# Will this change to a Trainium2 kernel pass its check?

The kernel runs 3 model parts in a row (internlm, longf, tinymoe) on the 8 cores of one Trainium2 chip. It is written with Tile and Bass and kept as a source tree under src/, which a build step joins into one file. The check builds it, runs it in the instruction-level simulator with the race detector on, and compares the outputs with a reference. The source before the change passes.

## The change

~~~diff
--- a/src/score.py
+++ b/src/score.py
@@ -3,8 +3,8 @@
 q J10 J11 K0 J12 F2 S0 J13 R3
 J20 T0 J21 K1 V0 J22 F3 S1 J23 R4 C
 J30 T1 J31 K2 V1 J32 F4 S2 J33
-J40 T2 J41 K3 V2 J42 S3 J43 y3 O1 T3
-K4 V3 O2 O0 S4 O3
+J40 T2 J41 K3 V2 J42 S3 J43 y3 T3
+K4 V3 O1 O2 O0 S4 O3
 """
 CROSSING = """
 X0 P0 H0 X1 P1 H1 Q0 N y2
@@ -12,11 +12,12 @@
 LONGF = """
 X2 x1 U1@1 U2@1 U3@1 P2 H2 a0 n0 T4 a1 a2 V4 g0 g1
 n1 x2 E1@2 g2 g3 y2
-n2 n3 n4 n5 O4 B M w0 t0 v0 w1 X3 P3 H3 t1 v1
-n6 Q1 w2 x3 U4@3 U0@3 Y0@3 E2@3 w3 t2 v2 y4 t3 v3 W o0
+n2 n3 n4 n5 n6 O4 B M w0 Q1 y8
 """
 TINYMOE = """
-m0 m1 L0 m2 A0 Y1 Y2 L1 o1 D0 A1 E3 Y3 L2 o2 D1 A2 E4 Y4 D2
-u0 u1 u2 d0 d1 d2 d3 d4 d5 o3 L3 A3 D3 L4 A4 D4 Z0 o4 Z1 Z2
+m0 x3 U4@3 U0@3 Y0@3 E2@3 m1 L0 m2 A0
+t0 v0 w1 X3 P3 H3 t1 v1 w2 t2 v2 w3 Y1 t3 v3 Y2 W o0
+L1 D0 A1 E3 Y3 L2 o1 D1 A2 E4 Y4 D2 o2
+L3 A3 u0 u1 u2 D3 d0 d1 d2 d3 d4 d5 o3 L4 A4 D4 Z0 o4 Z1 Z2
 """
 
~~~

## Review

The change reorders step names in three strings of the kernel's schedule: O1 moves after V3, Q1 moves ahead of the long chain, y8 is new, and the steps w1 to w3, t, v, X3 and U4@3 move into TINYMOE. Which files make up src/, so that the steps behind these names can be found?

~~~text
$ wc -l src/*
    1 src/NAME
  206 src/build.py
   64 src/common/arena.py
   28 src/common/consts.py
   11 src/common/evac.py
   18 src/common/exchange.py
   11 src/common/memory.py
   46 src/common/norms.py
    9 src/common/order.py
   14 src/common/pe.py
   26 src/common/program.py
   12 src/common/softmax.py
   23 src/common/stream.py
   11 src/common/types.py
   34 src/internlm/attention.py
   13 src/internlm/config.py
   22 src/internlm/loads.py
   13 src/internlm/output.py
   39 src/internlm/plan.py
   37 src/internlm/qkv.py
   25 src/internlm/tokens.py
   57 src/longf/attention.py
   23 src/longf/config.py
   32 src/longf/loads.py
   61 src/longf/near.py
   48 src/longf/own.py
   71 src/longf/plan.py
   14 src/longf/qkv.py
   13 src/longf/tokens.py
   11 src/main.py
  159 src/schedule.py
   21 src/score.py
   10 src/tinymoe/config.py
   28 src/tinymoe/experts.py
   18 src/tinymoe/loads.py
   19 src/tinymoe/output.py
   42 src/tinymoe/plan.py
   28 src/tinymoe/tokens.py
 1318 total
~~~

The listing shows src/score.py of 21 lines and src/schedule.py of 159 lines. What do lines 80 to 159 of src/schedule.py bind to the step names?

~~~text
$ cat -n src/schedule.py | sed -n '80,159p'
80	            lambda: near.lift(k, p),
81	            lambda: near.begin_lower(k, p),
82	            lambda: near.lower(k, self.link, p),
83	            lambda: near.finish(k, p),
84	        )
85	        near_attention = (
86	            lambda: attention2.weigh(k, p, group),
87	            lambda: attention2.flip_weights(k, p, group),
88	            lambda: (attention2.mix_values(k, p, group, p.near_mix[:]), attention2.gather_near(self.link, p)),
89	        )
90	        own_steps = (
91	            lambda: attention2.scatter_own(self.link, p),
92	            lambda: own.project(k, p),
93	            lambda: own.gather_mid(k, self.link, p),
94	            lambda: own.scatter_parts(self.link, p),
95	            lambda: (own.finish(k, self.link, p), own.store_output(k, p)),
96	        )
97	        return {
98	            "x": lambda n: k.marks.mark(n),
99	            "C": lambda: k.consts.late(),
100	            "y": lambda n: keep_warm(k.nc, k.flips.take("warm", [P, 512], F32)[:], p.w_o[:, 0, 0:512], 2 * n),
101	            "N": lambda: near.constants(k, p),
102	            "g": lambda n: near.spread_norm(k, p, n),
103	            "X": flip_tokens,
104	            "P": lambda j: qkv2.project(k, p, j),
105	            "H": lambda j: qkv2.flip_heads(k, p, j),
106	            "Q": lambda n: (near_links, last_links)[n](),
107	            "q": lambda: self.load(loads2.head_loads(k, p, self.pool_core)),
108	            "b": lambda: self.load(loads2.bias_loads(k, p, self.core)),
109	            "r": lambda: self.load(loads2.row_loads(k, p)),
110	            "B": lambda: self.load(loads2.step_bias_loads(k, p)),
111	            "W": lambda: self.load(loads2.own_loads(k, p, self.core)),
112	            "w": lambda j: attention2.weigh(k, p, tile(j)),
113	            "t": lambda j: attention2.flip_weights(k, p, tile(j)),
114	            "v": lambda j: attention2.mix_values(k, p, tile(j), p.mix[:, j * 128 : (j + 1) * 128]),
115	            "a": lambda n: near_attention[n](),
116	            "n": lambda n: near_steps[n](),
117	            "o": lambda n: own_steps[n](),
118	            "u": lambda f: own.lift(k, p, f),
119	            "d": lambda s: own.lower(k, p, s),
120	        }
121	    def tinymoe(self):
122	        k, p = self.k, self.three
123	        rows = self.two.near_y[:]
124	        sums, hidden = {}, {}
125	        def lift(x):
126	            sums[x] = experts3.lift(k, p, x)
127	        def gate(x):
128	            hidden[x] = experts3.gate(k, p, x, sums[x])
129	        def lower(x):
130	            if x == 0:
131	                self.sums = experts3.output_banks(k)
132	            experts3.lower(k, p, x, hidden[x], self.sums)
133	        token_steps = (
134	            lambda: tokens3.flip_tokens(k, p, rows),
135	            lambda: tokens3.scales(k, p, rows),
136	            lambda: tokens3.factors(k, p),
137	        )
138	        last_steps = (
139	            lambda: (output3.partial(k, p, self.sums, rows), output3.scatter(self.link, p)),
140	            lambda: output3.gather(k, self.link, p),
141	            lambda: output3.store(k, p),
142	        )
143	        return {
144	            "M": lambda: self.load(loads3.small_loads(k, p)),
145	            "E": lambda x: self.load(loads3.lift_loads(k, p, x)),
146	            "Y": lambda x: self.load(loads3.lower_loads(k, p, x)),
147	            "m": lambda n: token_steps[n](),
148	            "L": lift,
149	            "A": gate,
150	            "D": lower,
151	            "Z": lambda n: last_steps[n](),
152	        }
153	def run(tc, ins, outs, stack):
154	    with tc.manual_schedule():
155	        s = Schedule(Program(tc, ins, outs, stack))
156	        s.begin()
157	        for words in (score.INTERNLM, score.CROSSING, score.LONGF, score.TINYMOE):
158	            s.play(words)
159	        s.links.close()
~~~

Hazards so far: memory of the tiles the moved steps take, exchange counts. Where does Plan2 place its tiles and in which phases?

~~~text
$ cat -n src/longf/plan.py | sed -n '1,71p'
1	from src.common.arena import D, Ring
2	from src.common.memory import BIASES, EARLY, GATHERED, LATE, WEIGHTS2, WORK, WORK_END, X_OWN, Y_ALL
3	from src.common.types import BF16, CORES, F32, P
4	from src.longf.config import HALF, HEADS, HIDDEN_STEPS, NEAR, NEAR_PARTS, NEAR_TILES, NORMS, OWN, QKV, ROWS, STEPS, TILES, TOKENS, WIDTH
5	class Plan:
6	    def __init__(self, k):
7	        a = k.arena
8	        s = k.area(WEIGHTS2, X_OWN)
9	        self.w_qkv = s.take("w2_qkv", [P, STEPS, QKV], BF16, "load-attn2")
10	        self.w_o = s.take("w2_o", [P, STEPS, WIDTH], BF16, "load-ffn2")
11	        self.w_up = s.take("w2_up", [P, STEPS, HIDDEN_STEPS * P], BF16, "load-ffn2")
12	        self.w_down = s.take("w2_down", [P, HIDDEN_STEPS, WIDTH], BF16, "load-ffn2")
13	        s = k.area(BIASES, WORK)
14	        self.rows = s.take("rows", [ROWS, WIDTH], BF16, "load-ffn2")
15	        self.b_up = s.take("b_up", [HIDDEN_STEPS, P], BF16, "load-ffn2")
16	        self._attention(k)
17	        self._near(k)
18	        self._own(k)
19	    def _attention(self, k):
20	        s = k.area(EARLY, LATE)
21	        self.weights = s.ring("weights2", [P, 3, P], BF16, 4, "attn2-crit2")
22	        self.weightsT = s.ring("weights2T", [P, 3, P], BF16, 4, "attn2-crit2")
23	        self.small = s.ring("small2", [P, 4, HEADS], F32, 4, "attn2-crit2")
24	        self.qkv = s.take("qkv2", [P, TILES, QKV], BF16, "attn2-crit2")
25	        self.qkT = s.take("qk2T", [P, 2, TOKENS], BF16, "attn2-crit2")
26	        s = k.area(WORK, WORK_END - 1760)
27	        self.mix = s.take("mix2", [P, TOKENS], BF16, "attn2-ffn2")
28	        self.mix_all = s.take("mix2_all", [P, CORES, OWN], BF16, "attn2-ffn2")
29	        self.near_wide = s.take("near_wide", [NEAR, WIDTH], BF16, "crit2")
30	        self.weighted, self.flipped = {}, {}
31	    def _near(self, k):
32	        s = k.area(LATE, LATE + 12_288)
33	        self.xT = s.ring("x2T", [P, STEPS, P], BF16, 2, "attn2")
34	        self.near_mix = s.take("near_mix", [P, NEAR], BF16, "attn2-crit2")
35	        self.near_mix_all = s.take("near_mix_all", [P, CORES, NEAR], BF16, "attn2-crit2")
36	        self.near_mask = s.take("near_mask", [NEAR, NEAR_TILES * P], BF16, "attn2-crit2")
37	        self.picks = [s.take("pick", [P, NEAR], BF16, "attn2-crit2") for _ in range(2)]
38	        self.near_hidden = s.take("near_hidden", [P, HIDDEN_STEPS, NEAR], BF16, "crit2")
39	        self.near_mid = s.take("near_mid", [NEAR, WIDTH], BF16, "crit2")
40	        self.near_midT = s.take("near_midT", [P, STEPS, NEAR], BF16, "crit2")
41	        self.near_part = [s.take("near_part", [NEAR, width], BF16, "crit2") for width in NEAR_PARTS]
42	        s = k.area(D + 1536, GATHERED)
43	        self.norms = s.take("norms", [P, len(NORMS), WIDTH], BF16, "attn2-ffn2")
44	        s = k.area(GATHERED, GATHERED + 12_288)
45	        self.near_parts = [s.take("near_parts", [NEAR, CORES, width], BF16, "attn2-crit2") for width in NEAR_PARTS]
46	        s = k.area(Y_ALL, Y_ALL + 4096)
47	        self.near_sum = s.take("near_sum", [NEAR, WIDTH], F32, "crit2")
48	        s = k.area(WORK_END - 1760, WORK_END)
49	        self.near_y = s.take("near_y", [NEAR, WIDTH], BF16, "crit2-out")
50	        self.scratch = s.ring("scratch2", [P, 24], F32, 2, "crit2-ffn2")
51	    def _own(self, k):
52	        s = k.area(Y_ALL + 12_288, BIASES)
53	        self.part = s.take("part2", [P, CORES, STEPS, OWN], BF16, "ffn2")
54	        self.mid = s.take("mid2", [P, HALF], BF16, "ffn2")
55	        self.midT = s.take("mid2T", [P, STEPS, OWN], BF16, "ffn2")
56	        s = k.area(X_OWN, Y_ALL)
57	        self.sum = s.take("sum2", [P, HALF], F32, "ffn2")
58	        self.total = s.take("total2", [P, STEPS, OWN], BF16, "ffn2")
59	        s = k.area(WEIGHTS2, WEIGHTS2 + 4608)
60	        self.hidden = s.take("hidden2", [P, HIDDEN_STEPS, TOKENS], BF16, "ffn2-out")
61	        self.wide = s.take("wide2", [P, HALF], BF16, "ffn2-out")
62	        self.y = s.take("y2", [P, HALF], BF16, "ffn2-out")
63	        s = k.area(GATHERED + 12_288, GATHERED + 20_480)
64	        self.midT_all = s.take("mid2T_all", [P, CORES, STEPS, OWN], BF16, "attn2-ffn2")
65	        self.x_own = s.take("x2_own", [P, HALF], BF16, "attn2-ffn2")
66	        self.biases = s.take("biases", [P, HIDDEN_STEPS + STEPS], BF16, "attn2-ffn2")
67	        self.eighth = s.take("b_down_eighth", [P, STEPS], F32, "attn2-ffn2")
68	        s = k.area(D + 28_672, D + 36_864)
69	        self.parts = s.take("parts2", [P, CORES, STEPS * OWN], BF16, "attn2-ffn2")
70	        self.x_rows = k.nc.dram_tensor("x2_rows", [TOKENS, WIDTH], BF16)
71	        self.y_rows = k.nc.dram_tensor("y2_rows", [TOKENS, WIDTH], BF16)
~~~

Where does Plan3 place the expert weights and its other tiles?

~~~text
$ cat -n src/tinymoe/plan.py | sed -n '1,42p'
1	from src.common.arena import A, B, C, D
2	from src.common.memory import GATHERED, WORK, WORK_END, Y_ALL
3	from src.common.types import BF16, CORES, F32, P
4	from src.tinymoe.config import COLUMNS, EXPERTS, HIDDEN, HIDDEN_STEPS, SOURCE_WIDTH, STEPS, TOKENS, WIDTH
5	MATRIX = 12_288
6	PLACES = (
7	    (A, "attn1-moe", A + 2 * MATRIX, "attn1-moe"),
8	    (B, "load-moe", B + 2 * MATRIX, "load-moe"),
9	    (C + MATRIX, "ffn2-moe", C, "moe"),
10	    (A, "moe2", A + 2 * MATRIX, "moe2"),
11	    (B, "moe2", B + 2 * MATRIX, "moe2"),
12	)
13	class Plan:
14	    def __init__(self, k):
15	        a = k.arena
16	        self.gate, self.up, self.down = [], [], []
17	        for lift, lift_life, lower, lower_life in PLACES:
18	            self.gate.append(a.sbuf("gate", [P, STEPS, HIDDEN], BF16, lift, lift_life))
19	            self.up.append(a.sbuf("up", [P, STEPS, HIDDEN], BF16, lift + MATRIX, lift_life))
20	            self.down.append(a.sbuf("down", [P, HIDDEN_STEPS, WIDTH], BF16, lower, lower_life))
21	        s = k.area(Y_ALL, Y_ALL + 12_288)
22	        self.hT = s.take("hT", [P, STEPS, TOKENS], BF16, "moe-moe2")
23	        self.root = s.take("root3", [P, TOKENS], F32, "moe-moe2")
24	        self.factor = s.take("factor", [P, EXPERTS, TOKENS], F32, "moe-moe2")
25	        self.gated = s.ring("gated", [P, HIDDEN_STEPS, TOKENS], F32, 2, "moe-moe2")
26	        self.lifted = s.ring("lifted", [P, HIDDEN_STEPS, TOKENS], F32, 2, "moe-moe2")
27	        self.hidden = s.ring("hidden3", [P, HIDDEN_STEPS, TOKENS], BF16, 2, "moe-moe2")
28	        s = k.area(WORK + 13_824, WORK_END - 1760)
29	        self.mean_square = s.take("mean_square3", [TOKENS, 1], F32, "moe")
30	        self.scale = s.take("scale3", [TOKENS, 1], F32, "moe")
31	        self.high = s.take("high", [TOKENS, 1], BF16, "moe")
32	        self.low = s.take("low", [TOKENS, 1], F32, "moe")
33	        self.scales = s.take("scales", [TOKENS, 2, TOKENS], BF16, "moe")
34	        self.junk = a.sbuf("junk3", [TOKENS, SOURCE_WIDTH], BF16, D, "moe")
35	        s = k.area(Y_ALL - 256, Y_ALL)
36	        self.gain = s.take("gain3", [P, STEPS // 2, 2], BF16, "attn2-moe2")
37	        self.gates = s.take("gates", [TOKENS, EXPERTS], BF16, "attn2-moe2")
38	        s = k.area(GATHERED, GATHERED + 12_288)
39	        self.parts = s.take("parts3", [TOKENS, CORES, COLUMNS], F32, "ffn2-out")
40	        self.y_all = s.take("y3_all", [TOKENS, CORES, COLUMNS], BF16, "ffn2-out")
41	        self.total = s.take("total3", [TOKENS, COLUMNS], BF16, "ffn2-out")
42	        self.part = a.sbuf("part3", [TOKENS, WIDTH], F32, C, "moe2-out")
~~~

Where does Plan1 place its tiles, and until which phase does each live?

~~~text
$ cat -n src/internlm/plan.py | sed -n '1,39p'
1	from src.common.arena import A, C, D, Ring
2	from src.common.memory import BIASES, GATHERED, WORK, WORK_END, X_OWN, Y_ALL
3	from src.common.types import BF16, CORES, F32, P
4	from src.internlm.config import CHUNKS, COLUMNS, HEAD, QUERIES, STEPS, TILES, TURNED, WEIGHTS, WIDTH
5	ORDER = (1, 2, 3, 4, 0)
6	class Plan:
7	    def __init__(self, k):
8	        a = k.arena
9	        tiles = range(TILES)
10	        self.x = [a.sbuf("x", [P, WIDTH], BF16, C + 4096 * i, "load-attn1") for i in tiles]
11	        size, at, self.w = STEPS // CHUNKS, C + 20_480, []
12	        for c in range(CHUNKS):
13	            self.w.append([])
14	            for name, width in WEIGHTS:
15	                self.w[c].append(a.sbuf(name, [P, size, width], BF16, at, "load-attn1"))
16	                at += size * width * 2
17	        self.xT = Ring(a, "xT", [P, STEPS, P], BF16, D, 2, "attn1")
18	        self.mix_all = [a.sbuf("mix_all", [P, CORES, QUERIES, P], BF16, GATHERED + 4096 * i, "load-proj1") for i in tiles]
19	        self.w_o = a.sbuf("w_o", [P, CORES, QUERIES, COLUMNS], BF16, D + 28_672, "load-proj1")
20	        self.y = Ring(a, "y", [P, COLUMNS], BF16, D, 3, "proj1-attn2")
21	        self.x_own = a.sbuf("x_own", [P, TILES, COLUMNS], BF16, X_OWN, "load-proj1")
22	        self.y_all = [a.sbuf("y_all", [P, CORES, COLUMNS], BF16, Y_ALL + 4096 * ORDER.index(i), "load-attn2") for i in tiles]
23	        self.junk = Ring(a, "junk", [P, WIDTH], BF16, A + 24_576, 1, "load")
24	        s = k.area(WORK, WORK_END)
25	        self.gain = s.take("gain", [P, STEPS], BF16, "load-attn1")
26	        self.cos = s.take("cos", [P, TILES, HEAD // 2], BF16, "load-attn1")
27	        self.sin = s.take("sin", [P, TILES, HEAD // 2], BF16, "load-attn1")
28	        self.root = s.take("root", [P, TILES], F32, "load-attn1")
29	        self.mean_square = s.take("mean_square", [P, TILES], F32, "load-attn1")
30	        self.raw = s.ring("raw", [P, TURNED, HEAD], BF16, 1, "attn1")
31	        self.qk = s.ring("qk", [P, TURNED, HEAD], BF16, 1, "attn1")
32	        self.part = s.ring("part", [P, 2, TURNED, HEAD], BF16, 1, "attn1")
33	        self.qkT = s.take("qkT", [P, TILES, TURNED, P], BF16, "attn1")
34	        self.v = s.take("v", [P, TILES, HEAD], BF16, "attn1")
35	        self.weights = s.ring("weights", [P, TILES, P], BF16, 2, "attn1")
36	        self.weightsT = s.ring("weightsT", [P, TILES, QUERIES, P], BF16, 1, "attn1")
37	        self.small = s.ring("small", [P, 4, QUERIES], F32, 4, "attn1")
38	        self.mix = s.ring("mix", [P, QUERIES, P], BF16, 3, "attn1")
39	        self.flipped, self.projected, self.heads, self.weighted = {}, {}, {}, {}
~~~

The plans show Plan3 puts hT, root3, factor and three rings at Y_ALL to Y_ALL+12,288, where Plan1 places y_all tiles, and junk3 at D. m0, m1, m2 and A0 now come before X3. Which y_all tile does X3 read?

~~~text
$ cat -n src/longf/tokens.py | sed -n '1,13p'
1	from src.common.evac import copy
2	from src.common.pe import cut, flip
3	from src.common.types import BF16, P
4	from src.longf.config import FIRST_TILE, SOURCE_CORES, STEPS
5	def rows_of(before, j):
6	    return before.y_all[FIRST_TILE + j][:, 0:SOURCE_CORES, :].rearrange("t r c -> t (r c)")
7	def keep_rows(k, plan, before, j):
8	    k.nc.sync.dma_start(out=plan.x_rows[j * P : (j + 1) * P, :], in_=rows_of(before, j))
9	def flip_tokens(k, plan, before, j):
10	    plan.flipped[j] = plan.xT.take()
11	    bank = k.flips.take("flip", [P, STEPS, P], BF16)
12	    flip(k.nc, bank, cut(rows_of(before, j)), k.consts.ident)
13	    copy(k.nc, "dve", plan.flipped[j][:], bank[:])
~~~

X3 reads y_all[FIRST_TILE + 3]. What does lift in experts.py read, and how does lower accumulate in the output banks?

~~~text
$ cat -n src/tinymoe/experts.py | sed -n '1,28p'
1	from src.common.pe import chain
2	from src.common.types import ALU, F32, FN, P
3	from src.tinymoe.config import BANK_COLUMNS, EXPERTS, HIDDEN_STEPS, STEPS, TOKENS, WIDTH
4	def lift(k, plan, x):
5	    sums = []
6	    for w in (plan.gate[x], plan.up[x]):
7	        bank = k.lifts.take("lift", [P, HIDDEN_STEPS, TOKENS], F32)
8	        for f in range(HIDDEN_STEPS):
9	            chain(k.nc, bank[:, f, :], [(w[:, s, f * P : (f + 1) * P], plan.hT[:, s, :]) for s in range(STEPS)])
10	        sums.append(bank)
11	    return sums
12	def gate(k, plan, x, sums):
13	    nc = k.nc
14	    gated, lifted, hidden = plan.gated.take(), plan.lifted.take(), plan.hidden.take()
15	    wide = [P, HIDDEN_STEPS, TOKENS]
16	    nc.vector.tensor_tensor(gated[:], sums[0][:], plan.root[:].unsqueeze(1).to_broadcast(wide), ALU.mult)
17	    nc.scalar.activation(gated[:], gated[:], FN.Silu)
18	    nc.vector.tensor_tensor(lifted[:], sums[1][:], plan.factor[:, x, :].unsqueeze(1).to_broadcast(wide), ALU.mult)
19	    nc.vector.tensor_tensor(hidden[:], gated[:], lifted[:], ALU.mult)
20	    return hidden
21	def lower(k, plan, x, hidden, sums):
22	    for f in range(HIDDEN_STEPS):
23	        for c, bank in enumerate(sums):
24	            columns = plan.down[x][:, f, c * BANK_COLUMNS : (c + 1) * BANK_COLUMNS]
25	            first, last = (x, f) == (0, 0), (x, f) == (EXPERTS - 1, HIDDEN_STEPS - 1)
26	            k.nc.tensor.matmul(bank[:], lhsT=hidden[:, f, :], rhs=columns, start=first, stop=last)
27	def output_banks(k):
28	    return [k.arena.psum("down3", [TOKENS, BANK_COLUMNS], F32, bank) for bank in (1, 6, 7)][: WIDTH // BANK_COLUMNS]
~~~

What are the values of the addresses in memory.py?

~~~text
$ grep -rnE '^[A-Za-z_0-9, ()]+ = .*' src/common/memory.py
3:WEIGHTS2 = CONSTANTS_END
4:X_OWN = WEIGHTS2 + 23_040
5:Y_ALL = X_OWN + 2560
6:BIASES = Y_ALL + 5 * 4096
7:WORK = BIASES + 1792
8:WORK_END = END
9:EARLY = C
10:LATE = C + 12_288
11:GATHERED = D + 8192
~~~

What do FIRST_TILE, NEAR, STEPS and the widths come to?

~~~text
$ cat -n src/longf/config.py | sed -n '1,23p'
1	TOKENS = 512
2	WIDTH = 768
3	TILES = TOKENS // 128
4	HEAD = 64
5	HEADS = 2
6	WORKERS = 6
7	STEPS = WIDTH // 128
8	QKV = 3 * HEADS * HEAD
9	HIDDEN = 3072
10	HIDDEN_STEPS = HIDDEN // 8 // 128
11	OWN = TOKENS // 8
12	HALF = WIDTH // 2
13	SCALE = 0.125
14	EPS = 1e-5
15	WINDOW = 128
16	FIRST_TILE = 1
17	SOURCE_CORES = 3
18	NEAR = 96
19	NEAR_TILES = 3
20	NEAR_PARTS = (512, 256)
21	NORMS = ("g_a", "b_a", "g_m", "b_m")
22	ROW_QKV, ROW_O, ROW_DOWN, ROW_NORMS = 0, 1, 2, 3
23	ROWS = ROW_NORMS + len(NORMS)
~~~

memory.py puts LATE at C + 12,288, the place of gate[2], loaded by E2@3, and of the x2T ring, written by X3; the old line 15 had X3 before E2@3, now it is after. What do the docs say of tiles that overlap by a fixed offset?

~~~text
$ grep -rnE 'overlap|offset=|stale|another tile|released' docs
(library or docs, not printed)
~~~

The docs listing pointed to 02-tile.md, line 48: a tile placed by hand gets waits on its first write. What does the section say of an older tile that is read after a newer one was written on its bytes?

~~~text
$ cat -n docs/trainium-docs/programming-models/02-tile.md | sed -n '44,64p'
(library or docs, not printed)
~~~

Which lines of the longf qkv step read plan.flipped?

~~~text
$ grep -rnE 'flipped|qkT\[|qkv\[' src/longf/qkv.py
9:    chain(k.nc, out[:], [bias, *((plan.flipped[j][:, s, :], plan.w_qkv[:, s, :]) for s in range(STEPS))])
10:    copy(k.nc, "act", plan.qkv[:, j, :], out[:])
13:    flip(k.nc, bank, [plan.qkv[:, j, n * WIDE : (n + 1) * WIDE] for n in range(2)], k.consts.ident)
14:    copy(k.nc, "dve", plan.qkT[:, :, j * P : (j + 1) * P], bank[:])
~~~

02-tile.md, lines 46 to 64, shows that the first write of an offset tile waits for the last use of tiles written earlier on its bytes. Does the check find the cycle between X3 and L2?

## Verdict

1. The change plays E2@3 before X3 P3 H3, and L2 after both. Before, X3 and P3 (score.py line 15) came before E2@3 (line 16).
2. gate[2] lies at C + 12,288 (tinymoe/plan.py line 9) and spans 12,288 bytes. LATE is C + 12,288 (memory.py line 10). The x2T ring starts there; its fourth take uses slot 3 % 2 = 1, bytes LATE + 1,536 to LATE + 3,072, inside gate[2].
3. Before, the E2 load waited for P3, the reader of x2T (longf/qkv.py line 9). Now the copy of X3 (longf/tokens.py line 13) is the later write on these bytes, and Tile makes it wait for the last use of gate[2], the matmuls of L2 (experts.py line 9).
4. P3 waits on the tensor engine for that copy, and L2 stands behind P3 on the same engine under manual_schedule. This cycle should fire: deadlock.
5. X3 reads y_all[4] at Y_ALL + 12,288, where the Plan3 area ends.
6. Open: the exchange semaphores after the move of Q1, the w_o rows for y8, and the move of O1. They weigh less than step 4.

Forecast: deadlock.

## The check

~~~text
tile_stack_internlm_longf_tinymoe.py: 36 modules, 1150 lines
E   concourse.bass_interp.DeadlockException: Deadlock detected!
E   Tile x2T_274_1662 (needed by I-1670, InstTensorCopy from src/common/evac.py:6) is waiting for a slot of tag 'x2T_274' (without tag= or offset=, a tile's tag is its name) of pool 'arena' (bufs=1); live tiles on the bytes of that tag's free slots: gate_82_196.
E   If tiles on the same bytes must be live at the same time, give one of them other bytes, for example with offset= or a larger ring window.
Core 0 deadlocked waiting for tile slot x2T_274_1662 (space=SB, bytes=196608, tag=Some("x2T_274_arena_97")) in I-1670
(cores stuck: [0]; every core's waits and its program are in check.log)
1 failed
~~~

## Finding the cause

The build showed the cycle: x2T_274 waits while gate_82 is live on its bytes. A cure moves E2@3 behind P3; then the cycled load semaphores decide. How many loads lie in step W of the longf part?

~~~text
$ cat -n src/longf/loads.py | sed -n '1,32p'
1	import concourse.bass as bass
2	from src.common.stream import Load
3	from src.common.types import P
4	from src.longf.config import HALF, HEAD, HEADS, HIDDEN_STEPS, NORMS, OWN, ROW_DOWN, ROW_NORMS, ROW_O, ROW_QKV, STEPS, WIDTH, WORKERS
5	HEAD_COLUMNS = HEADS * HEAD
6	def by_step(src):
7	    return src.rearrange("(s p) n -> p s n", p=P)
8	def head_loads(k, plan, core):
9	    mine = bass.ds((core % WORKERS) * HEAD_COLUMNS, HEAD_COLUMNS)
10	    for n, name in enumerate("qkv"):
11	        columns = slice(n * HEAD_COLUMNS, (n + 1) * HEAD_COLUMNS)
12	        yield Load(plan.w_qkv, plan.w_qkv[:, :, columns], by_step(k.ins[f"longf_w_{name}"][:, mine]), "gpsimd")
13	def bias_loads(k, plan, core):
14	    k.nc.gpsimd.memset(plan.rows[ROW_QKV : ROW_QKV + 1, 3 * HEAD_COLUMNS :], 0.0)
15	    mine = bass.ds((core % WORKERS) * HEAD_COLUMNS, HEAD_COLUMNS)
16	    for n, name in enumerate("qkv"):
17	        columns = slice(n * HEAD_COLUMNS, (n + 1) * HEAD_COLUMNS)
18	        yield Load(plan.rows, plan.rows[ROW_QKV : ROW_QKV + 1, columns], k.ins[f"longf_b_{name}"][mine].unsqueeze(0))
19	    for row, name in ((ROW_O, "b_o"), (ROW_DOWN, "b_down"), *((ROW_NORMS + n, name) for n, name in enumerate(NORMS))):
20	        yield Load(plan.rows, plan.rows[row : row + 1, :], k.ins[f"longf_{name}"][:].unsqueeze(0))
21	    yield Load(plan.b_up, plan.b_up[:], k.ins["longf_b_up"][:].rearrange("(s p) -> s p", p=P))
22	def row_loads(k, plan):
23	    for name in ("w_o", "w_up", "w_down"):
24	        tile = getattr(plan, name)
25	        yield Load(tile, tile[:], by_step(k.ins[f"longf_{name}"][:, :]))
26	def step_bias_loads(k, plan):
27	    for name, columns in (("b_up", slice(0, HIDDEN_STEPS)), ("b_down", slice(HIDDEN_STEPS, None))):
28	        yield Load(plan.biases, plan.biases[:, columns], k.ins[f"longf_{name}"][:].rearrange("(s p) -> p s", p=P), "gpsimd")
29	def own_loads(k, plan, core):
30	    for h in range(2):
31	        src = plan.x_rows[bass.ds(core * OWN, OWN), h * HALF : (h + 1) * HALF]
32	        yield Load(plan.x_own, plan.x_own[h * OWN : (h + 1) * OWN, :], src)
~~~

Does store_output in output.py take stream semaphores?

~~~text
$ cat -n src/internlm/output.py | sed -n '1,13p'
1	from src.common.pe import chain
2	from src.common.types import ALU, CORES, F32, P
3	from src.internlm.config import COLUMNS, QUERIES
4	def project_out(k, link, plan, i):
5	    out = k.outputs.take("proj", [P, COLUMNS], F32)
6	    heads = [(r, g) for r in range(CORES) for g in range(QUERIES)]
7	    chain(k.nc, out[:], [(plan.mix_all[i][:, r, g, :], plan.w_o[:, r, g, :]) for r, g in heads])
8	    y = plan.y.take()
9	    k.nc.vector.tensor_tensor(y[:], out[:], plan.x_own[:, i, :], ALU.add)
10	    link.gather(plan.y_all[i][:], y[:], "R t c -> S t R c")
11	def store_output(k, plan, i):
12	    rows = k.outs[0][i * P : (i + 1) * P, :]
13	    k.nc.sync.dma_start(out=rows, in_=plan.y_all[i][:].rearrange("t r c -> t (r c)"))
~~~

Which other instances are reported in the log of the last check, besides the tile slot of x2T?

~~~text
$ grep -rnE 'waiting for|live tiles|SemaphoreRace|RaceCondition' check.log
3:Core 0, ins I-1673, InstMatmult from src/common/pe.py:6 deadlocked waiting for instruction I-1670, InstTensorCopy from src/common/evac.py:6 to complete in instruction I-1673
4:Core 0, ins I-1674, InstMatmult from src/common/pe.py:6 deadlocked waiting for instruction I-1670, InstTensorCopy from src/common/evac.py:6 to complete in instruction I-1674
5:Core 0, ins I-1674, InstMatmult from src/common/pe.py:6 deadlocked waiting for instruction I-1673, InstMatmult from src/common/pe.py:6 to start in instruction I-1674
6:Core 0, ins I-1675, InstMatmult from src/common/pe.py:6 deadlocked waiting for instruction I-1670, InstTensorCopy from src/common/evac.py:6 to complete in instruction I-1675
7:Core 0, ins I-1675, InstMatmult from src/common/pe.py:6 deadlocked waiting for instruction I-1674, InstMatmult from src/common/pe.py:6 to start in instruction I-1675
8:Core 0, ins I-1676, InstMatmult from src/common/pe.py:6 deadlocked waiting for instruction I-1670, InstTensorCopy from src/common/evac.py:6 to complete in instruction I-1676
9:Core 0, ins I-1676, InstMatmult from src/common/pe.py:6 deadlocked waiting for instruction I-1675, InstMatmult from src/common/pe.py:6 to start in instruction I-1676
10:Core 0, ins I-1677, InstMatmult from src/common/pe.py:6 deadlocked waiting for instruction I-1670, InstTensorCopy from src/common/evac.py:6 to complete in instruction I-1677
11:Core 0, ins I-1677, InstMatmult from src/common/pe.py:6 deadlocked waiting for instruction I-1676, InstMatmult from src/common/pe.py:6 to start in instruction I-1677
12:Core 0, ins I-1678, InstMatmult from src/common/pe.py:6 deadlocked waiting for instruction I-1670, InstTensorCopy from src/common/evac.py:6 to complete in instruction I-1678
13:Core 0, ins I-1678, InstMatmult from src/common/pe.py:6 deadlocked waiting for instruction I-1677, InstMatmult from src/common/pe.py:6 to start in instruction I-1678
14:Core 0, ins I-1679, InstTensorCopy from src/common/evac.py:4 deadlocked waiting for instruction I-1678, InstMatmult from src/common/pe.py:6 to complete in instruction I-1679
15:Core 0, ins I-1681, InstMatmult from src/common/pe.py:9 deadlocked waiting for instruction I-1679, InstTensorCopy from src/common/evac.py:4 to complete in instruction I-1681
16:Core 0, ins I-1681, InstMatmult from src/common/pe.py:9 deadlocked waiting for instruction I-1678, InstMatmult from src/common/pe.py:6 to start in instruction I-1681
17:Core 0, ins I-1682, InstMatmult from src/common/pe.py:9 deadlocked waiting for instruction I-1679, InstTensorCopy from src/common/evac.py:4 to complete in instruction I-1682
18:Core 0, ins I-1682, InstMatmult from src/common/pe.py:9 deadlocked waiting for instruction I-1681, InstMatmult from src/common/pe.py:9 to start in instruction I-1682
19:Core 0, ins I-1683, InstTensorCopy from src/common/evac.py:6 deadlocked waiting for instruction I-1682, InstMatmult from src/common/pe.py:9 to complete in instruction I-1683
[cut]
~~~

own_loads yields two loads, store_output uses no stream semaphore, and the printed part of the log shows one chain of waits that leads back to the x2T copy, I-1670. Does the kernel pass once E2@3 stands behind X3 P3 H3?

The message names x2T_274, written by the copy I-1670, waiting while gate_82 is live on its bytes. X3 makes the fourth take of the x2T ring, the second of its two slots, at LATE + 1,536 (C + 13,824), inside gate[2], which lies from C + 12,288 on for 12,288 bytes. The change moved E2@3 to the first line of TINYMOE (score.py), ahead of X3 P3, while its reader L2 stays behind them. The copy of X3 therefore waits for the release of gate[2] after the matmuls of L2; these stand behind the matmuls of P3 on the tensor engine, and P3 waits for the copy. The phases "attn2" and "ffn2-moe" in the plans do not follow the score, so the arena did not object.

~~~diff
--- a/src/score.py
+++ b/src/score.py
@@ -15,8 +15,8 @@
 n2 n3 n4 n5 n6 O4 B M w0 Q1 y8
 """
 TINYMOE = """
-m0 x3 U4@3 U0@3 Y0@3 E2@3 m1 L0 m2 A0
-t0 v0 w1 X3 P3 H3 t1 v1 w2 t2 v2 w3 Y1 t3 v3 Y2 W o0
+m0 x3 U4@3 U0@3 Y0@3 m1 L0 m2 A0
+t0 v0 w1 X3 P3 H3 E2@3 t1 v1 w2 t2 v2 w3 Y1 t3 v3 Y2 W o0
 L1 D0 A1 E3 Y3 L2 o1 D1 A2 E4 Y4 D2 o2
 L3 A3 u0 u1 u2 D3 d0 d1 d2 d3 d4 d5 o3 L4 A4 D4 Z0 o4 Z1 Z2
 """
~~~

The build likely orders the kernel: the load of gate[2] waits for P3, the last reader of x2T, and L2 follows as before. The run likely passes with matching values. The exchange opened by Q1 before w1 to v3, and the use of the load semaphores in the new order, are the remaining doubts.

~~~text
tile_stack_internlm_longf_tinymoe.py: 36 modules, 1150 lines
Relative error of output 0 in the simulator: 3.731e-03
Relative error of output 1 in the simulator: 7.224e-03
Relative error of output 2 in the simulator: 8.281e-03
1 passed
~~~

## Why

In src/score.py the change played E2@3, which loads gate[2], before X3 and P3, with L2, the reader of gate[2], after them. X3 makes the fourth take of the two-slot x2T ring; its slot, at C + 13,824, lies inside gate[2], which spans 12,288 bytes from C + 12,288. The copy of X3 waited for gate[2] to be released, P3 waited for that copy, and the matmuls of L2 stood behind those of P3. The build ended in "Deadlock detected!", naming x2T_274 and live tile gate_82. The only edit of the passing try moved E2@3 behind X3 P3 H3, which bears the mechanism out. The order that failed had the load of gate[2] before X3 and L2 after P3; the source before the change and the passing version have X3 and P3 before that load.

Read before the verdict: src/schedule.py:80-159, src/longf/plan.py:1-71, src/tinymoe/plan.py:1-42, src/internlm/plan.py:1-39, src/longf/tokens.py:1-13, src/tinymoe/experts.py:1-28, src/longf/config.py:1-23, docs/trainium-docs/programming-models/02-tile.md:44-64.
